# Will this change to a Trainium2 kernel pass its check?

The kernel runs 3 model parts in a row (beit, qwen317, starcoder3) on the 8 cores of one Trainium2 chip. It is written with Tile and Bass and kept as a source tree under src/, which a build step joins into one file. The check builds it, runs it in the instruction-level simulator with the race detector on, and compares the outputs with a reference. The source before the change passes.

## The change

~~~diff
--- a/src/beit/load.py
+++ b/src/beit/load.py
@@ -2,7 +2,7 @@
 from src.beit.config import ORDER, SLOT, TILES
 from src.common.consts import VECS, column
 from src.common.kit import ADD, MUL
-WQKV, BV, TOEP, WO, WUP, FILL, WDOWN, END = 2, 8, 9, 10, 12, 13, 17, 18
+WQKV, BV, TOEP, WO, WUP, FILL, WDOWN, END = 2, 8, 9, 10, 12, 13, 20, 22
 X = (0, 1, 5, 6, 7)
 SEMS = ("b_pre", "b_ga", "b_own")
 OWN = 7 * 16
@@ -27,7 +27,8 @@
     for dst, src in out:
         k.nc.sync.dma_start(out=dst, in_=src).then_inc(k.sem["b_own"], 16)
 def down_load(k):
-    return [(k.sb("b_wdown")[:], rows(k, "beit_w_down"), MIXED)]
+    down = rows(k, "beit_w_down")
+    return [(k.sb("b_wdown")[:, m : m + 2, :], down[:, m : m + 2, :], MIXED) for m in (0, 2)]
 def by_eight(w):
     return w.rearrange("(p j) c -> p j c", j=8)
 def gains(k, engine):
--- a/src/beit/mlp.py
+++ b/src/beit/mlp.py
@@ -33,7 +33,8 @@
     g = int(a >= EARLY)
     t = a - GROUPS[g][0]
     if a == 0:
-        stream.landed(k, nc, load.WDOWN)
+        for n in (0, 1):
+            stream.landed(k, nc, load.WDOWN + n)
         nc.wait_ge(s["o_d"], RESIDUAL + 2 * TILES)
     for n in halves:
         beit, qwen = (("d_ed", "x_ed"), ("d_ea", "x_ea"))[n]
--- a/src/common/mlp.py
+++ b/src/common/mlp.py
@@ -37,7 +37,8 @@
     def part(c, m0, m1):
         for m in range(m0, m1):
             if c == 0 and a == 0:
-                stream.landed(k, nc, M.down_load + m)
+                for p in range(M.down_loads):
+                    stream.landed(k, nc, M.down_load + M.down_loads * m + p)
             bank = FIRST_BANK if c == 0 else 4 + c % 4
             mm = nc.matmul(k.bank(bank), k.sb("m_hid")[:, a, m, :], columns(k.sb(M.down)[:, m, :], M, c), start=m == 0, stop=m == 5)
         if m1 == 6:
--- a/src/common/stream.py
+++ b/src/common/stream.py
@@ -1,16 +1,21 @@
 from src.common.sems import RING
 RUN = 1024
+DEPTH = 3
 def names():
     return [f"ring{n}" for n in range(RING)]
-def issue(k, loads, first, first_short=1 << 30):
+def issue(k, loads, first, beside=False):
     sp = k.nc.sync
     for n, (out, src, credit) in enumerate(loads, first):
-        if n >= RING:
-            sp.wait_ge(k.sem[f"ring{n % RING}"], 16 * (n // RING))
-        long = n >= first_short and len(src.shape) == 2 and src.shape[1] > RUN
+        before = n - (DEPTH if beside else RING)
+        if before >= 0:
+            landed(k, sp, before)
+        long = beside and len(src.shape) == 2 and src.shape[1] > RUN
         for name, count in credit or ():
             sp.wait_ge(k.sem[name], count)
         sp.dma_start(out=out, in_=src, max_dma_last_dim=RUN if long else None).then_inc(k.sem[f"ring{n % RING}"], 16)
 def landed(k, engine, n):
     engine.wait_ge(k.sem[f"ring{n % RING}"], 16 * (n // RING + 1))
+def all_landed(k, engine, n):
+    for m in range(n - RING + 1, n + 1):
+        landed(k, engine, m)
 
--- a/src/qwen/load.py
+++ b/src/qwen/load.py
@@ -2,25 +2,27 @@
 from src.common.kit import MUL
 WQ = FILL
 WKV = WQ + 1
-WO = BEIT_END + 1
-WDOWN = WO + 3
-GATE_UP = (WKV + 2, BEIT_END, WO + 1, WO + 2)
+UP = BEIT_END + 4
+WO = UP + 8
+WDOWN = WO + 2
 END = WDOWN + 6
 SEMS = ("q_small_in", "q_gain")
 def projection(k, name, lo, n, credits):
     return k.sb("q_wqkv")[:, :, lo : lo + n], rows(k, f"qwen317_w_{name}"), credits
-def gate_up(k, n, half, credits):
-    at = slice(half * 8, half * 8 + 8)
+def gate_up(k, n, pair, credits):
+    at = slice(pair * 2, pair * 2 + 2)
     return k.sb("q_wgu")[:, at, n, :], rows(k, f"qwen317_w_{('gate', 'up')[n]}")[:, at, :], credits
 def first_loads(k):
-    out = [projection(k, "q", 0, 256, None), projection(k, "k", 256, 128, None), projection(k, "v", 384, 128, None), gate_up(k, 0, 0, None)]
+    out = [projection(k, "q", 0, 256, None), projection(k, "k", 256, 128, None), projection(k, "v", 384, 128, None)]
+    out += [gate_up(k, 0, t, None) for t in range(4)]
     assert len(out) == BEIT_WDOWN - FILL
     return out
 def loads(k):
-    normed, handed, added, joined = (("h_in1", 16),), (("y_in1", 16), ("ss_in1", 16)), (("o_in0", 16),), (("h2_in0", 16),)
-    out = [gate_up(k, 0, 1, MIXED), (k.sb("q_wo")[:], rows(k, "qwen317_w_o"), normed), gate_up(k, 1, 0, handed), gate_up(k, 1, 1, handed)]
+    handed, added, joined = (("y_in0", 16),), (("o_in0", 16),), (("h2_in0", 16),)
+    out = [gate_up(k, 0, t, MIXED) for t in range(4, 8)] + [gate_up(k, 1, t, handed) for t in range(8)]
+    out += [(k.sb("q_wo")[:, g, :], rows(k, "qwen317_w_o")[:, g, :], handed) for g in range(2)]
     down = rows(k, "qwen317_w_down")
-    out += [(k.sb("q_wdown")[:, m, :], down[:, m, :], (handed, added, joined)[m // 2]) for m in range(6)]
+    out += [(k.sb("q_wdown")[:, m, :], down[:, m, :], added if m < 2 else joined) for m in range(6)]
     assert len(out) == END - BEIT_END
     return out
 def small_sp(k):
--- a/src/qwen/mlp.py
+++ b/src/qwen/mlp.py
@@ -6,13 +6,12 @@
 from src.qwen.config import FT
 class M:
     arrived, gathered, input, tiles, order = "h2_in", "q_h2_all", "q_hx", FT, 0
-    down, down_load, part, recv = "q_wdown", load.WDOWN, "q_part", "q_recv"
+    down, down_load, down_loads, part, recv = "q_wdown", load.WDOWN, 1, "q_part", "q_recv"
     unit, half, first, chunks, blocks, sent = 0, 0, 0, 4, None, 32
 def up_pe(k, u, at=None):
     nc, s, a, c = k.nc.tensor, k.sem, u // CHUNKS, u % CHUNKS
     if u == 0:
-        for n in load.GATE_UP:
-            stream.landed(k, nc, n)
+        stream.all_landed(k, nc, load.WO - 1)
         nc.wait_ge(s["root"], ROOT_QMLP + 1)
     if u >= 2:
         nc.wait_ge(s["m_h"], u - 1)
--- a/src/qwen/oproj.py
+++ b/src/qwen/oproj.py
@@ -9,7 +9,8 @@
 def pe(k, a, c0=0, c1=4):
     nc, s = k.nc.tensor, k.sem
     if a == 0 and c0 == 0:
-        stream.landed(k, nc, load.WO)
+        for n in (0, 1):
+            stream.landed(k, nc, load.WO + n)
     nc.wait_ge(s["q_me"], a + 1)
     if a:
         nc.wait_ge(s["x_ed"], 2)
--- a/src/sections/first.py
+++ b/src/sections/first.py
@@ -148,6 +148,6 @@
     stream.issue(k, q_load.first_loads(k), b_load.FILL)
     q_load.small_sp(k)
     consts.loads(k, k.nc.sync, 2)
-    stream.issue(k, b_load.down_load(k), b_load.WDOWN)
-    stream.issue(k, q_load.loads(k), b_load.END, b_load.END)
+    stream.issue(k, b_load.down_load(k), b_load.WDOWN, True)
+    stream.issue(k, q_load.loads(k), b_load.END, True)
 
--- a/src/sections/second.py
+++ b/src/sections/second.py
@@ -22,8 +22,8 @@
     s_mlp.up_pe(k, 0)
     s_norm.rows_pe(k, 0)
     s_mlp.up_pe(k, 1, {12: lambda: mlp.turn_pe(k, S, 0)})
-    s_mlp.up_pe(k, 2, {4: lambda: s_norm.sum_pe(k, 1), 12: lambda: mlp.turn_pe(k, S, 1), 20: lambda: s_norm.total_pe(k, 1)})
-    mlp.down_pe(k, S, 0)
+    s_mlp.up_pe(k, 2, {12: lambda: mlp.turn_pe(k, S, 1), 16: lambda: s_norm.sum_pe(k, 1)})
+    mlp.down_pe(k, S, 0, {0: lambda: s_norm.total_pe(k, 1)})
     s_norm.rows_pe(k, 1)
 def act(k):
     k.warm("Silu", 3)
@@ -101,7 +101,7 @@
     s_mlp.bias_pool(k, 1)
 def sp(k):
     sp = k.nc.sync
-    stream.issue(k, s_load.loads(k), s_load.WUP, s_load.WUP)
+    stream.issue(k, s_load.loads(k), s_load.WUP, True)
     for name, count in (("m_ed", 7), ("m_ea", 7), ("f_p", 6)):
         sp.wait_ge(k.sem[name], count)
     sp.nop().then_inc(k.sem["end2"], 1)
--- a/src/star/load.py
+++ b/src/star/load.py
@@ -2,24 +2,25 @@
 from src.common.mlp import CHUNKS
 from src.qwen.load import END as QWEN_END
 WUP = QWEN_END
-GROUP = 4
-BUP = WUP + 6
+GROUP, PARTS = 2, 3
+BUP = WUP + 12
 BDOWN = BUP + 1
 WDOWN = BDOWN + 1
-END = WDOWN + 2 * CHUNKS
+END = WDOWN + 2 * CHUNKS * PARTS
 def loads(k):
     out, up = [], rows(k, "starcoder3_w_up")
-    summed, normed, added = (("o_in1", 16), ("x_o", 8), ("p_sent", 32)), (("h2_in1", 16),), (("p_in0", 16),)
-    for n in range(6):
+    for n in range(12):
         at = slice(n * GROUP, (n + 1) * GROUP)
-        out.append((k.sb("s_wup")[:, at, :], up[:, at, :], (summed, summed, normed, normed, normed, added)[n]))
+        out.append((k.sb("s_wup")[:, at, :], up[:, at, :], (("o_in1", 16), ("x_o", 8), ("p_sent", 32))))
     out.append((k.sb("s_bup")[0:1, :], k.ins["starcoder3_b_up"][:].unsqueeze(0), (("m_o", 8),)))
     bias = k.ins["starcoder3_b_down"][:].rearrange("(j c) -> j c", j=8)
     out.append((k.sb("s_bd")[:], bias.unsqueeze(0).to_broadcast([16, 8, 384]), None))
     down = rows(k, "starcoder3_w_down")
-    windows = added, added, (("h3_in0", 16),), (("p_in1", 16),), (("m_u", 6),), None
+    windows = (("p_in0", 16),), (("h3_in0", 16),), (("m_u", 6),)
     for m in range(2 * CHUNKS):
-        out.append((k.sb("s_wdown")[:, m, :], down[:, m, :], windows[m]))
+        for n in range(PARTS):
+            at = slice(n * 1024, (n + 1) * 1024)
+            out.append((k.sb("s_wdown")[:, m, at], down[:, m, at], windows[m // 2]))
     assert len(out) == END - WUP
     return out
 
--- a/src/star/mlp.py
+++ b/src/star/mlp.py
@@ -14,7 +14,7 @@
     return min(n, 1), slice(lo * CHUNK_X, hi * CHUNK_X), BANK[n]
 class M:
     arrived, gathered, input, tiles, order = "h3_in", "s_h_all", "s_hx", FT, 8
-    down, down_load, part, recv = "s_wdown", load.WDOWN, "s_part", "s_recv"
+    down, down_load, down_loads, part, recv = "s_wdown", load.WDOWN, load.PARTS, "s_part", "s_recv"
     unit, half, first, chunks, blocks, sent = 6, 2, 8, 6, BLOCKS, 64
     before = 4
 def order_dve(k, a):
~~~

## Review

The change alters how far loads run ahead on the ring and the load numbering across the beit, qwen and star loads, and credits of the qwen and star loads. Where is each ring semaphore waited on and where are the load numbers used in src/?

~~~text
$ grep -rnE 'landed\(|stream\.|RING|down_load|GATE_UP|WDOWN|down_pe|first_short' src
src/qwen/mlp.py:9:    down, down_load, part, recv = "q_wdown", load.WDOWN, "q_part", "q_recv"
src/qwen/mlp.py:14:        for n in load.GATE_UP:
src/qwen/mlp.py:15:            stream.landed(k, nc, n)
src/qwen/load.py:1:from src.beit.load import END as BEIT_END, FILL, MIXED, WDOWN as BEIT_WDOWN, rows
src/qwen/load.py:6:WDOWN = WO + 3
src/qwen/load.py:7:GATE_UP = (WKV + 2, BEIT_END, WO + 1, WO + 2)
src/qwen/load.py:8:END = WDOWN + 6
src/qwen/load.py:17:    assert len(out) == BEIT_WDOWN - FILL
src/qwen/qkv.py:20:                stream.landed(k, nc, n)
src/qwen/oproj.py:12:        stream.landed(k, nc, load.WO)
src/main.py:31:LOCAL = [*stream.names(), *counts.SEMS, *consts.SEMS, *b_load.SEMS, *b_fold.SEMS, *b_ln1.SEMS, *b_attn.SEMS, *b_oproj.SEMS, *b_mlp.SEMS, *b_tail.SEMS,
src/sections/third.py:10:    mlp.down_pe(k, S, 1)
src/sections/first.py:26:    b_mlp.down_pe(k, 0)
src/sections/first.py:27:    b_mlp.down_pe(k, 1)
src/sections/first.py:30:    b_mlp.down_pe(k, 2)
src/sections/first.py:42:    b_mlp.down_pe(k, 3)
src/sections/first.py:46:    b_mlp.down_pe(k, 4, (0,))
src/sections/first.py:48:    b_mlp.down_pe(k, 4, (1,))
src/sections/first.py:146:    stream.issue(k, b_load.first_loads(k), 0)
src/sections/first.py:148:    stream.issue(k, q_load.first_loads(k), b_load.FILL)
src/sections/first.py:151:    stream.issue(k, b_load.down_load(k), b_load.WDOWN)
src/sections/first.py:152:    stream.issue(k, q_load.loads(k), b_load.END, b_load.END)
src/sections/second.py:17:    mlp.down_pe(k, Q, 0)
src/sections/second.py:21:    mlp.down_pe(k, Q, 1)
src/sections/second.py:26:    mlp.down_pe(k, S, 0)
src/sections/second.py:104:    stream.issue(k, s_load.loads(k), s_load.WUP, s_load.WUP)
src/common/stream.py:1:from src.common.sems import RING
src/common/stream.py:4:    return [f"ring{n}" for n in range(RING)]
src/common/stream.py:5:def issue(k, loads, first, first_short=1 << 30):
src/common/stream.py:8:        if n >= RING:
src/common/stream.py:9:            sp.wait_ge(k.sem[f"ring{n % RING}"], 16 * (n // RING))
src/common/stream.py:10:        long = n >= first_short and len(src.shape) == 2 and src.shape[1] > RUN
src/common/stream.py:13:        sp.dma_start(out=out, in_=src, max_dma_last_dim=RUN if long else None).then_inc(k.sem[f"ring{n % RING}"], 16)
src/common/stream.py:14:def landed(k, engine, n):
src/common/stream.py:15:    engine.wait_ge(k.sem[f"ring{n % RING}"], 16 * (n // RING + 1))
src/common/mlp.py:35:def down_pe(k, M, a, after=None):
src/common/mlp.py:40:                stream.landed(k, nc, M.down_load + m)
src/common/sems.py:1:RING = 6
src/beit/mlp.py:14:        stream.landed(k, nc, load.WUP)
src/beit/mlp.py:31:def down_pe(k, a, halves=(0, 1)):
(54 lines in all)
~~~

Hazard A: a new credit may let a load overwrite bytes that another tile still uses. Where are the weight tiles q_wgu, q_wo, q_wdown, b_wdown, s_wup, s_wdown placed?

~~~text
$ grep -rnE 'q_wgu|q_wo\b|q_wdown|b_wdown|s_wup|s_wdown|s_bup|s_bd\b|q_wqkv' src
src/qwen/mlp.py:9:    down, down_load, part, recv = "q_wdown", load.WDOWN, "q_part", "q_recv"
src/qwen/mlp.py:23:        mm = nc.matmul(k.bank(u % 2), k.sb(f"q_hx{a}")[:, j, :], k.sb("q_wgu")[:, j, :, c * CHUNK : (c + 1) * CHUNK], start=j == 0, stop=j == FT - 1)
src/qwen/plan.py:6:    weights, end = stack(W2, ("q_wqkv", (128, 16, 512), BF), ("q_wo", (128, 2, 2048), BF), ("q_wgu", (128, 16, 2, 768), BF), ("q_wdown", (128, 6, 2048), BF))
src/qwen/load.py:11:    return k.sb("q_wqkv")[:, :, lo : lo + n], rows(k, f"qwen317_w_{name}"), credits
src/qwen/load.py:14:    return k.sb("q_wgu")[:, at, n, :], rows(k, f"qwen317_w_{('gate', 'up')[n]}")[:, at, :], credits
src/qwen/load.py:21:    out = [gate_up(k, 0, 1, MIXED), (k.sb("q_wo")[:], rows(k, "qwen317_w_o"), normed), gate_up(k, 1, 0, handed), gate_up(k, 1, 1, handed)]
src/qwen/load.py:23:    out += [(k.sb("q_wdown")[:, m, :], down[:, m, :], (handed, added, joined)[m // 2]) for m in range(6)]
src/qwen/qkv.py:23:        mm = nc.matmul(k.bank(a), k.sb(f"q_hT{a}")[:, j, :], k.sb("q_wqkv")[:, j, :], start=j == 0, stop=j == FT - 1)
src/qwen/oproj.py:23:            mm = nc.matmul(k.bank(4 + c), k.sb("q_mixT")[:, a, g, :], k.sb("q_wo")[:, g, c * 512 : (c + 1) * 512], start=g == 0, stop=g == 1)
src/sections/third.py:5:USED = ("spread", "ident", "ones", "m_hid", "m_tok", "s_hx1", "s_bup", "s_wup", "s_wdown", "s_part", "s_recv", "s_res", *FIRST_USED)
src/beit/mlp.py:47:            mm = nc.matmul(k.bank(PAIR[a] + n), k.sb(f"b_hidT{g}")[:, m, t * 128 : (t + 1) * 128], k.sb("b_wdown")[:, m, n * 512 : (n + 1) * 512], start=m == 0, stop=m == MT - 1)
src/beit/plan.py:6:                       ("b_wup", (128, 8, 512), BF), ("b_wdown", (128, 4, 1024), BF))
src/beit/load.py:30:    return [(k.sb("b_wdown")[:], rows(k, "beit_w_down"), MIXED)]
src/star/mlp.py:17:    down, down_load, part, recv = "s_wdown", load.WDOWN, "s_part", "s_recv"
src/star/mlp.py:37:    nc.matmul(ps, k.sb("ones")[0:1, :], k.sb("s_bup")[0:1, c * CHUNK : (c + 1) * CHUNK], start=True, stop=False)
src/star/mlp.py:44:        mm = nc.matmul(ps, k.sb(f"s_hx{a}")[:, j, :], k.sb("s_wup")[:, j, c * CHUNK : (c + 1) * CHUNK], start=False, stop=j == FT - 1)
src/star/mlp.py:55:    nc.tensor_tensor(k.sb("s_res")[:, a, :], k.sb("s_xr")[:, a, :], k.sb("s_bd")[:], ADD).then_inc(s["z_b"], 1)
src/star/plan.py:6:    up, end = stack(W1, ("s_wup", (128, 24, 768), BF), ("s_bd", (128, 384), BF), ("s_res", (128, 2, 384), F32),
src/star/plan.py:9:    down, end = stack(W2, ("s_wdown", (128, 6, 3072), BF), ("s_y2", (128, 2, 384), BF))
src/star/plan.py:13:    small, end = stack(ACTS + 58_880, ("s_bup", (1, 768), BF), ("s_t", (128, 2, 256), F32))
src/star/load.py:15:        out.append((k.sb("s_wup")[:, at, :], up[:, at, :], (summed, summed, normed, normed, normed, added)[n]))
src/star/load.py:16:    out.append((k.sb("s_bup")[0:1, :], k.ins["starcoder3_b_up"][:].unsqueeze(0), (("m_o", 8),)))
src/star/load.py:18:    out.append((k.sb("s_bd")[:], bias.unsqueeze(0).to_broadcast([16, 8, 384]), None))
src/star/load.py:22:        out.append((k.sb("s_wdown")[:, m, :], down[:, m, :], windows[m]))
~~~

The first grep printed 40 of its 54 lines, so the users of landed are not all listed; src/common/mlp.py line 35 already takes an argument after. What does src/common/mlp.py do with after, and which tiles and banks does down_pe use?

~~~text
$ cat -n src/common/mlp.py | sed -n '1,78p'
1	from src.common import exchange, stream
2	from src.common.kit import ACT, BF
3	CHUNKS, CHUNK = 3, 256
4	SEMS = ("m_o", "m_u", "m_s", "m_h", "m_t", "m_e", "m_d", "m_ed", "m_ea", "p_sent")
5	REMOTE = ("p_in0", "p_in1", "p_in2", "p_in3", "p_in4", "p_in5")
6	ROWS = [("m_hid", (128, 2, 6, 128), BF), ("m_silu", (128, 2, CHUNK), BF)]
7	FIRST_BANK = 2
8	def order_dve(k, M, a):
9	    nc, s = k.nc.vector, k.sem
10	    nc.wait_ge(s[f"{M.arrived}{a}"], exchange.LANDED)
11	    if not a:
12	        nc.wait_ge(s["d_sent"], 5 * exchange.SENT)
13	    for g in range(M.tiles // 4):
14	        out = k.sb(f"{M.input}{a}")[:, 4 * g : 4 * g + 4, :].rearrange("p j (r q) -> p r j q", q=16)
15	        src = k.sb(f"{M.gathered}{a}")[:, :, 64 * g : 64 * g + 64].rearrange("p r (j q) -> p r j q", q=16)
16	        nc.tensor_copy(out, src).then_inc(s["m_o"], 1)
17	def ordered(k, M, a, j):
18	    if j % 4 == 0:
19	        k.nc.tensor.wait_ge(k.sem["m_o"], M.order + M.tiles // 4 * a + j // 4 + 1)
20	def turn_pe(k, M, u):
21	    nc, s, n, a = k.nc.tensor, k.sem, M.unit + u, u // CHUNKS
22	    nc.wait_ge(s["m_h"], n + 1)
23	    nc.wait_ge(s["m_e"], n)
24	    if u % CHUNKS == 0:
25	        nc.wait_ge(s["m_ed"], (M.first + M.chunks * a) // 2)
26	    for m in range(2):
27	        t = nc.transpose(k.bank_bf(4)[:, m * 128 : (m + 1) * 128], k.sb("m_tok")[:, n % 2, m * 128 : (m + 1) * 128], k.sb("ident")[:])
28	    t.then_inc(s["m_t"], 1)
29	def turn_dve(k, M, u):
30	    nc, s, n, a, c = k.nc.vector, k.sem, M.unit + u, u // CHUNKS, u % CHUNKS
31	    nc.wait_ge(s["m_t"], n + 1)
32	    if c == 0 and M.half:
33	        nc.wait_ge(s["m_d"], M.before * (a + 1))
34	    nc.tensor_copy(k.sb("m_hid")[:, a, 2 * c : 2 * c + 2, :], k.bank_bf(4)[:, 0:CHUNK].rearrange("p (m t) -> p m t", m=2)).then_inc(s["m_e"], 1)
35	def down_pe(k, M, a, after=None):
36	    nc, s, n = k.nc.tensor, k.sem, M.first + M.chunks * a
37	    def part(c, m0, m1):
38	        for m in range(m0, m1):
39	            if c == 0 and a == 0:
40	                stream.landed(k, nc, M.down_load + m)
41	            bank = FIRST_BANK if c == 0 else 4 + c % 4
42	            mm = nc.matmul(k.bank(bank), k.sb("m_hid")[:, a, m, :], columns(k.sb(M.down)[:, m, :], M, c), start=m == 0, stop=m == 5)
43	        if m1 == 6:
44	            mm.then_inc(s["m_d"], 1)
45	            if after and c in after:
46	                after[c]()
47	    if n:
48	        nc.wait_ge(s["m_ed"], n // 2)
49	        nc.wait_ge(s["m_ea"], n // 2)
50	    nc.wait_ge(s["m_e"], M.unit + CHUNKS * a + 2)
51	    for c in (0, 1):
52	        part(c, 0, 4)
53	    turn_pe(k, M, CHUNKS * a + 2)
54	    nc.wait_ge(s["m_e"], M.unit + CHUNKS * (a + 1))
55	    for c in (0, 1):
56	        part(c, 4, 6)
57	    for c in range(2, M.chunks):
58	        if c >= 4:
59	            nc.wait_ge(s["m_ea" if c % 2 else "m_ed"], (n + c - 4) // 2 + 1)
60	        part(c, 0, 6)
61	def columns(w, M, c):
62	    return w.rearrange("p (j c x) -> p c j x", j=M.blocks, x=512 // M.blocks)[:, c] if M.blocks else w[:, c * 512 : (c + 1) * 512]
63	def down_dve(k, M, a):
64	    empty(k, k.nc.vector, M, a, 0)
65	def down_act(k, M, a):
66	    empty(k, k.nc.scalar, M, a, 1)
67	def empty(k, engine, M, a, odd):
68	    s = k.sem
69	    if M.sent:
70	        engine.wait_ge(s["p_sent"], M.sent)
71	    for c in range(odd, M.chunks, 2):
72	        engine.wait_ge(s["m_d"], M.first + M.chunks * a + c + 1)
73	        out, ps = k.sb(M.part)[:, a, c * 512 : (c + 1) * 512], k.bank(4 + c % 4 if c else FIRST_BANK)
74	        if odd:
75	            engine.activation(out, ps, ACT.Copy).then_inc(s["m_ea"], 1)
76	        else:
77	            engine.tensor_copy(out, ps).then_inc(s["m_ed"], 1)
78	def down_pool_pieces(k, M, a, pieces):
~~~

Hazard B: the moved sum_pe and total_pe calls may change a count or PSUM use. What is the order of PE and ACT, and of DVE up to line 80, in src/sections/second.py?

~~~text
$ cat -n src/sections/second.py | sed -n '1,80p'
1	from src.beit import tail as b_tail
2	from src.common import exchange, mlp, stream
3	from src.common.counts import TABLE
4	from src.qwen import mlp as q_mlp
5	from src.qwen import oproj as q_oproj
6	from src.star import load as s_load
7	from src.star import mlp as s_mlp
8	from src.star import norm as s_norm
9	Q, S = q_mlp.M, s_mlp.M
10	def pe(k):
11	    q_mlp.up_pe(k, 0)
12	    q_oproj.sum_pe(k, 1)
13	    b_tail.late_pe(k)
14	    q_mlp.up_pe(k, 1, {8: lambda: mlp.turn_pe(k, Q, 0), 12: lambda: q_oproj.square_pe(k, 1)})
15	    q_mlp.up_pe(k, 2, {4: lambda: b_tail.rows_pe(k), 8: lambda: mlp.turn_pe(k, Q, 1)})
16	    k.nc.tensor.wait_ge(k.sem["t_a"], 5)
17	    mlp.down_pe(k, Q, 0)
18	    q_mlp.up_pe(k, 3)
19	    q_mlp.up_pe(k, 4, {8: lambda: mlp.turn_pe(k, Q, 3)})
20	    q_mlp.up_pe(k, 5, {0: lambda: s_norm.sum_pe(k, 0), 8: lambda: mlp.turn_pe(k, Q, 4), 12: lambda: s_norm.total_pe(k, 0)})
21	    mlp.down_pe(k, Q, 1)
22	    s_mlp.up_pe(k, 0)
23	    s_norm.rows_pe(k, 0)
24	    s_mlp.up_pe(k, 1, {12: lambda: mlp.turn_pe(k, S, 0)})
25	    s_mlp.up_pe(k, 2, {4: lambda: s_norm.sum_pe(k, 1), 12: lambda: mlp.turn_pe(k, S, 1), 20: lambda: s_norm.total_pe(k, 1)})
26	    mlp.down_pe(k, S, 0)
27	    s_norm.rows_pe(k, 1)
28	def act(k):
29	    k.warm("Silu", 3)
30	    q_mlp.up_act(k, 0)
31	    k.table(TABLE)
32	    q_oproj.rows_act(k, 1)
33	    k.warm("Silu", 6)
34	    q_mlp.up_act(k, 1)
35	    b_tail.rows_act(k)
36	    q_mlp.up_act(k, 2)
37	    mlp.down_act(k, Q, 0)
38	    q_mlp.up_act(k, 3)
39	    q_mlp.up_act(k, 4)
40	    s_norm.out_act(k, 0)
41	    k.table(TABLE)
42	    s_norm.root_act(k, 0)
43	    k.warm("Silu", 7)
44	    q_mlp.up_act(k, 5)
45	    mlp.down_act(k, Q, 1)
46	    k.warm("Gelu_apprx_tanh", 4)
47	    s_mlp.up_act(k, 0)
48	    s_norm.rows_act(k, 0)
49	    s_mlp.up_act(k, 1)
50	    s_norm.out_act(k, 1)
51	    k.table(TABLE)
52	    s_norm.root_act(k, 1)
53	    k.warm("Gelu_apprx_tanh", 5)
54	    s_mlp.up_act(k, 2)
55	    mlp.down_act(k, S, 0)
56	    s_norm.rows_act(k, 1)
57	def dve(k):
58	    mlp.order_dve(k, Q, 0)
59	    q_mlp.up_dve(k, 0)
60	    q_oproj.rows_dve(k, 1)
61	    mlp.turn_dve(k, Q, 0)
62	    b_tail.late_dve(k)
63	    q_oproj.norm_dve(k, 1)
64	    for u in (1, 2):
65	        q_mlp.up_dve(k, u)
66	        mlp.turn_dve(k, Q, u)
67	    mlp.down_dve(k, Q, 0)
68	    mlp.order_dve(k, Q, 1)
69	    q_mlp.up_dve(k, 3)
70	    mlp.turn_dve(k, Q, 3)
71	    q_mlp.up_dve(k, 4)
72	    s_norm.out_dve(k, 0)
73	    mlp.turn_dve(k, Q, 4)
74	    s_norm.moments_dve(k, 0)
75	    s_norm.norm_dve(k, 0)
76	    q_mlp.up_dve(k, 5)
77	    mlp.turn_dve(k, Q, 5)
78	    mlp.down_dve(k, Q, 1)
79	    s_mlp.order_dve(k, 0)
80	    s_norm.order_dve(k, 0)
~~~

The second section moves total_pe 1 into down_pe, where src/common/mlp.py line 46 runs it after chunk 0 while chunk 1 holds bank 5 open. Which load numbers and banks does src/star/mlp.py use?

~~~text
$ cat -n src/star/mlp.py | sed -n '1,75p'
1	from src.common import exchange, stream
2	from src.common.consts import column
3	from src.common.kit import ACT, ADD, MUL
4	from src.common.mlp import CHUNK, CHUNKS, ordered
5	from src.star import load
6	from src.star.config import FT, WRAP
7	SEMS = ("z_b", "z_p", "z_y")
8	REMOTE = ("y2_in0", "y2_in1", "y2_in2", "y2_in3")
9	BLOCKS, CHUNK_X = 8, 64
10	PIECES = ((0, 6), (0, 3), (3, 5), (5, 6))
11	BANK = (3, 3, 0, 1)
12	def piece(n):
13	    lo, hi = PIECES[n]
14	    return min(n, 1), slice(lo * CHUNK_X, hi * CHUNK_X), BANK[n]
15	class M:
16	    arrived, gathered, input, tiles, order = "h3_in", "s_h_all", "s_hx", FT, 8
17	    down, down_load, part, recv = "s_wdown", load.WDOWN, "s_part", "s_recv"
18	    unit, half, first, chunks, blocks, sent = 6, 2, 8, 6, BLOCKS, 64
19	    before = 4
20	def order_dve(k, a):
21	    nc, s = k.nc.vector, k.sem
22	    nc.wait_ge(s[f"{M.arrived}{a}"], exchange.LANDED)
23	    if a:
24	        nc.wait_ge(s["p_sent"], M.sent)
25	    for j in range(FT):
26	        out = k.sb(f"{M.input}{a}")[:, j, :].rearrange("p (r q) -> p r q", q=16)
27	        src = k.sb(f"{M.gathered}{a}")[:, :, j % WRAP * 16 : j % WRAP * 16 + 16]
28	        op = nc.tensor_scalar(out, src, column(k, "starcoder3_g_m", j), column(k, "starcoder3_b_m", j), MUL, ADD)
29	        if j % 4 == 3:
30	            op.then_inc(s["m_o"], 1)
31	def up_pe(k, u, at=None):
32	    nc, s, a, c, n = k.nc.tensor, k.sem, u // CHUNKS, u % CHUNKS, M.unit + u
33	    if u == 0:
34	        stream.landed(k, nc, load.BUP)
35	    nc.wait_ge(s["m_h"], n - 1)
36	    ps = k.bank(n % 2)[:, 0:CHUNK]
37	    nc.matmul(ps, k.sb("ones")[0:1, :], k.sb("s_bup")[0:1, c * CHUNK : (c + 1) * CHUNK], start=True, stop=False)
38	    for j in range(FT):
39	        ordered(k, M, a, j)
40	        if u == 0 and j % load.GROUP == 0:
41	            stream.landed(k, nc, load.WUP + j // load.GROUP)
42	        if at and j in at:
43	            at[j]()
44	        mm = nc.matmul(ps, k.sb(f"s_hx{a}")[:, j, :], k.sb("s_wup")[:, j, c * CHUNK : (c + 1) * CHUNK], start=False, stop=j == FT - 1)
45	    mm.then_inc(s["m_u"], 1)
46	def up_act(k, u):
47	    nc, s, n = k.nc.scalar, k.sem, M.unit + u
48	    nc.wait_ge(s["m_u"], n + 1)
49	    nc.wait_ge(s["m_t"], n - 1)
50	    nc.activation(k.sb("m_tok")[:, n % 2, :], k.bank(n % 2)[:, 0:CHUNK], ACT.Gelu_apprx_tanh).then_inc(s["m_h"], 1)
51	def bias_pool(k, a):
52	    nc, s = k.nc.gpsimd, k.sem
53	    stream.landed(k, nc, load.BDOWN)
54	    nc.wait_ge(s["f_rows"], 2 * a + 2)
55	    nc.tensor_tensor(k.sb("s_res")[:, a, :], k.sb("s_xr")[:, a, :], k.sb("s_bd")[:], ADD).then_inc(s["z_b"], 1)
56	def sum_pe(k, n):
57	    nc, s, (a, cols, bank), (lo, hi) = k.nc.tensor, k.sem, piece(n), PIECES[n]
58	    recv = k.sb("s_recv")[:, a, lo * 512 : hi * 512].rearrange("p (c j x) -> p j c x", j=BLOCKS, x=CHUNK_X)
59	    nc.wait_ge(s[f"p_in{2 + n}"], exchange.LANDED)
60	    if n < 2:
61	        nc.wait_ge(*((s["z_y"], 1) if n else (s["f_rows"], 4)))
62	    for j in range(BLOCKS):
63	        mm = nc.matmul(k.bank(bank)[:, 0 : (hi - lo) * CHUNK_X], k.sb("spread")[:, 7 - j : 135 - j], recv[:, j], start=j == 0, stop=j == BLOCKS - 1)
64	    mm.then_inc(s["z_p"], 1)
65	def rows_dve(k, n):
66	    nc, s, (a, cols, bank) = k.nc.vector, k.sem, piece(n)
67	    nc.wait_ge(s["z_b"], a + 1)
68	    nc.wait_ge(s["z_p"], n + 1)
69	    nc.tensor_tensor(k.sb("s_y2")[:, a, cols], k.bank(bank)[:, 0 : cols.stop - cols.start], k.sb("s_res")[:, a, cols], ADD).then_inc(s["z_y"], 1)
70	def rows_pool(k, n):
71	    a, cols, _ = piece(n)
72	    k.nc.gpsimd.wait_ge(k.sem["z_y"], n + 1)
73	    exchange.to_first(k, [(lambda rank: k.sb(f"y2_sb{n}")[:, rank, :], k.sb("s_y2")[:, a, cols])], f"y2_in{n}")
~~~

Which banks, counts and waits does the star norm use on each engine?

~~~text
$ cat -n src/star/norm.py | sed -n '1,80p'
1	from src.common import exchange, rows
2	from src.common.counts import ROOT_STAR, STAT_STAR
3	from src.common.kit import ACT, ADD, FREE, MAX, MUL, SUB
4	from src.star.config import WRAP
5	SEMS = ("f_p", "f_d", "f_sq", "f_x", "f_rows")
6	REMOTE = ("h3_in0", "h3_in1", "y1_in")
7	ROWS, RES = 256, 384
8	def sum_pe(k, a):
9	    nc, s = k.nc.tensor, k.sem
10	    nc.wait_ge(s[f"p_in{a}"], exchange.LANDED)
11	    nc.wait_ge(*((s["f_rows"], 2) if a else (s["root"], ROOT_STAR)))
12	    rows.add_up(k, k.bank(3), k.sb("q_recv")[:, a, :], WRAP).then_inc(s["f_p"], 1)
13	def out_dve(k, a):
14	    nc, s, y1 = k.nc.vector, k.sem, k.sb("q_y1T")[:, a, 0:256]
15	    nc.wait_ge(s["f_p"], 3 * a + 1)
16	    nc.tensor_tensor(y1, k.bank(3)[:, 0:256], k.sb("q_x1T")[:, a, :], ADD).then_inc(s["f_d"], 1)
17	    nc.wait_ge(s["f_d"], 7 * a + 1)
18	    tok = k.sb("r_tok")[:, a, :].rearrange("p (h s q) -> p s h q", h=2, q=16)
19	    halves = y1.rearrange("p (h n q) -> p h q n", h=2, q=16)
20	    nc.tensor_reduce(tok[:, 0, :, :], halves, axis=FREE, op=ADD)
21	    nc.wait_ge(s["f_sq"], a + 1)
22	    nc.tensor_reduce(tok[:, 1, :, :], k.sb("r_sq")[:, a, :].rearrange("p (h q n) -> p h q n", h=2, q=16), axis=FREE, op=ADD).then_inc(s["stat"], 1)
23	def out_act(k, a):
24	    nc, s = k.nc.scalar, k.sem
25	    nc.wait_ge(s["f_d"], 7 * a + 1)
26	    out = k.sb("r_sq")[:, a, :].rearrange("p (h q n) -> p h n q", h=2, q=16)
27	    nc.activation(out, k.sb("q_y1T")[:, a, 0:256].rearrange("p (h n q) -> p h n q", h=2, q=16), ACT.Square).then_inc(s["f_sq"], 1)
28	def order_dve(k, a):
29	    nc, s, y1 = k.nc.vector, k.sem, k.sb("q_y1T")[:, a, :]
30	    nc.tensor_copy(y1[:, 256:384], y1[:, 0:128]).then_inc(s["f_x"], 1)
31	    if a:
32	        nc.wait_ge(s["f_rows"], 2)
33	    nc.tensor_copy(k.sb("s_xa")[:].rearrange("p (t q j) -> p t j q", t=2, q=16), y1[:, 0:256].rearrange("p (j t q) -> p t j q", t=2, q=16))
34	    nc.wait_ge(s["f_x"], 2 * a + 1)
35	    nc.tensor_copy(k.sb("s_xb")[:].rearrange("p (t q j) -> p t j q", t=3, q=16), y1.rearrange("p (j t q) -> p t j q", t=3, q=16)).then_inc(s["f_x"], 1)
36	def rows_pe(k, a):
37	    nc, s, ps = k.nc.tensor, k.sem, k.bank_bf(3)
38	    nc.wait_ge(s["f_x"], 2 * a + 2)
39	    for n in range(5):
40	        src = k.sb("s_xa")[:, n * 128 : (n + 1) * 128] if n < 2 else k.sb("s_xb")[:, (n - 2) * 128 : (n - 1) * 128]
41	        t = nc.transpose(ps[:, n * 128 : (n + 1) * 128], src, k.sb("ident")[:])
42	    t.then_inc(s["f_p"], 1)
43	def total_pe(k, a):
44	    nc, s, tok = k.nc.tensor, k.sem, k.sb("r_tok")[:, a, :]
45	    nc.wait_ge(s["stat"], STAT_STAR + a + 1)
46	    nc.matmul(k.bank(3)[:, 256:288], k.sb("mean2")[:].to_broadcast([128, 128]), tok[:, 0:32], start=True, stop=False)
47	    nc.matmul(k.bank(3)[:, 256:288], k.sb("mean1")[:].to_broadcast([128, 128]), tok[:, 32:64], start=False, stop=True).then_inc(s["f_p"], 1)
48	def rows_act(k, a):
49	    nc, s = k.nc.scalar, k.sem
50	    nc.wait_ge(s["f_p"], 3 * a + 3)
51	    nc.activation(k.sb("q_y1")[:, a, :], k.bank_bf(3)[:, 0:ROWS], ACT.Copy).then_inc(s["f_rows"], 1)
52	    nc.activation(k.sb("s_xr")[:, a, :], k.bank_bf(3)[:, ROWS : ROWS + RES], ACT.Copy).then_inc(s["f_rows"], 1)
53	def rows_pool(k, a):
54	    k.nc.gpsimd.wait_ge(k.sem["f_rows"], 2 * a + 1)
55	    def place(rank):
56	        return k.y1_all[a * 128 + 16 * rank : a * 128 + 16 * rank + 16, :].rearrange("q (j c) -> (q j) c", j=8)
57	    exchange.to_first(k, [(place, k.sb("q_y1")[:, a, :])], "y1_in")
58	def moments_dve(k, a):
59	    nc, s, ps = k.nc.vector, k.sem, k.bank(3)
60	    mean, sq, var = (k.sb("s_mom")[:, a, n * 16 : (n + 1) * 16] for n in range(3))
61	    nc.wait_ge(s["f_p"], 3 * a + 2)
62	    nc.tensor_copy(mean, ps[:, 256:272]).then_inc(s["f_d"], 1)
63	    nc.wait_ge(s["f_d"], 7 * a + 2)
64	    nc.tensor_tensor(sq, mean, mean, MUL).then_inc(s["f_d"], 1)
65	    nc.wait_ge(s["f_d"], 7 * a + 3)
66	    nc.tensor_tensor(var, ps[:, 272:288], sq, SUB).then_inc(s["f_d"], 1)
67	    nc.wait_ge(s["f_d"], 7 * a + 4)
68	    nc.tensor_scalar(var, var, 0.0, 0.0, MAX, ADD).then_inc(s["f_d"], 1)
69	def root_act(k, a):
70	    nc, s = k.nc.scalar, k.sem
71	    nc.wait_ge(s["f_d"], 7 * a + 5)
72	    rows.inverse_root(k, k.sb("r_rs")[:, a, :], k.sb("s_mom")[:, a, 32:48], ROOT_STAR + a - 5, k.sb("eps5")[:])
73	def norm_dve(k, a):
74	    nc, s, rs, y1 = k.nc.vector, k.sem, k.sb("r_rs")[:, a, :], k.sb("q_y1T")[:, a, 0:256]
75	    t, h = k.sb("s_t")[:, a, :], k.sb("s_h")[:, a, :]
76	    nc.tensor_tensor(rows.tiles(t), rows.tiles(y1), rows.each_tile(k.sb("s_mom")[:, a, 0:16], WRAP), SUB).then_inc(s["f_d"], 1)
77	    nc.wait_ge(s["root"], ROOT_STAR + a + 1)
78	    nc.wait_ge(s["f_d"], 7 * a + 6)
79	    nc.tensor_tensor(rows.tiles(h), rows.tiles(t), rows.each_tile(rs, WRAP), MUL).then_inc(s["f_d"], 1)
80	def norm_pool(k, a):
~~~

The up half of q_wgu now takes y_in0 in place of y_in1 and ss_in1, q_wo takes y_in0 in place of h_in1, and rows 0 to 3 of q_wdown move to o_in0 and h2_in0. Where does src/qwen/plan.py place q_wgu, q_wo and q_wdown?

~~~text
$ cat -n src/qwen/plan.py | sed -n '1,50p'
1	from src.common import mlp
2	from src.common.arena import stack
3	from src.common.kit import BF, F32
4	from src.common.layout import ACTS, TAIL, W1, W2
5	def plan():
6	    weights, end = stack(W2, ("q_wqkv", (128, 16, 512), BF), ("q_wo", (128, 2, 2048), BF), ("q_wgu", (128, 16, 2, 768), BF), ("q_wdown", (128, 6, 2048), BF))
7	    assert end == ACTS
8	    early, end = stack(TAIL, ("q_ss", (16, 2), F32), ("q_ss_all", (128, 2), F32), ("q_cs", (128, 2, 2, 64), BF), ("q_gn", (128, 2, 128), BF))
9	    attn, end = stack(W1, ("q_hT0", (128, 16, 128), BF), ("q_hT1", (128, 16, 128), BF), ("q_rope", (128, 2, 3, 2, 64), F32),
10	                      ("q_qk", (128, 2, 3, 128), BF), ("q_qkT", (128, 2, 3, 128), BF), ("q_junk", (128, 3, 128), BF), ("q_v", (128, 2, 128), BF), ("q_p", (128, 2, 2, 256), BF),
11	                      ("q_pT", (128, 2, 4, 128), BF), ("q_small", (128, 64), F32))
12	    assert end <= W1 + 27_136
13	    attn2, _ = stack(W1, ("q_opart", (128, 2, 2048), BF))
14	    attn3, end = stack(ACTS + 45_568, ("b_hg", (128, 2, 256), BF), ("q_mixT", (128, 2, 2, 128), BF))
15	    attn4, end = stack(ACTS + 49_152, ("q_tab", (128, 2, 2, 3, 2, 64), F32))
16	    rows, _ = stack(W2 + 73_728, ("vec_rows2", (128, 128), BF), ("q_gnrow", (1, 256), BF))
17	    wide = [row for name in ("q_h_all", "q_h2_all") for row in stack(ACTS, (f"{name}0", (128, 8, 256), BF))[0] + stack(ACTS + 33_792, (f"{name}1", (128, 8, 256), BF))[0]]
18	    recv, _ = stack(ACTS + 4_096, ("q_recv_o", (128, 2, 2048), BF))
19	    recv2, _ = stack(ACTS + 4_096, ("q_recv", (128, 2, 2048), BF))
20	    inputs = stack(ACTS + 20_480, ("q_hx0", (128, 16, 128), BF))[0] + stack(ACTS + 26_624, ("q_hx1", (128, 16, 128), BF))[0]
21	    tok, _ = stack(TAIL + 64, ("m_tok", (128, 2, 256), BF))
22	    part, _ = stack(ACTS + 12_288, ("q_part", (128, 2, 2048), BF))
23	    acts, end = stack(ACTS + 40_960, ("q_x1T", (128, 2, 256), F32), ("q_h2T", (128, 2, 256), BF), ("q_y1T", (128, 2, 384), BF), ("q_y1", (128, 2, 256), BF),
24	                      *mlp.ROWS, ("r_sq", (128, 2, 256), F32), ("r_g", (128, 2, 256), F32), ("r_tok", (128, 2, 64), F32), ("r_rs", (128, 2, 16), F32),
25	                      ("s_mom", (128, 2, 48), F32), ("s_h", (128, 2, 256), BF))
26	    assert end <= ACTS + 58_880, end - ACTS
27	    return weights + early + attn + attn2 + attn3 + attn4 + rows + recv + recv2 + wide + inputs + tok + part + acts
~~~

Which tiles and offsets does src/star/plan.py give?

~~~text
$ cat -n src/star/plan.py | sed -n '1,50p'
1	from src.common.arena import stack
2	from src.common.kit import BF, F32
3	from src.common.layout import ACTS, W1, W2
4	from src.star import mlp
5	def plan():
6	    up, end = stack(W1, ("s_wup", (128, 24, 768), BF), ("s_bd", (128, 384), BF), ("s_res", (128, 2, 384), F32),
7	                    ("s_xa", (128, 256), BF), ("s_xb", (128, 384), BF), ("s_xr", (128, 2, 384), BF))
8	    assert end <= W2
9	    down, end = stack(W2, ("s_wdown", (128, 6, 3072), BF), ("s_y2", (128, 2, 384), BF))
10	    assert end <= W2 + 61_440
11	    recv, end = stack(W2 + 86_016, ("s_recv", (128, 2, 3072), BF))
12	    assert end == ACTS
13	    small, end = stack(ACTS + 58_880, ("s_bup", (1, 768), BF), ("s_t", (128, 2, 256), F32))
14	    assert end <= ACTS + 63_360
15	    outs, end = stack(W2 + 73_728, *((f"y2_sb{n}", (128, 8, (hi - lo) * mlp.CHUNK_X), BF) for n, (lo, hi) in enumerate(mlp.PIECES)))
16	    assert end <= W2 + 86_016
17	    part, end = stack(W2 + 61_440, ("s_part", (128, 2, 3072), BF))
18	    assert end == W2 + 73_728
19	    wide, _ = stack(ACTS + 20_480, ("s_h_all0", (128, 8, 256), BF), ("s_h_all1", (128, 8, 256), BF))
20	    inputs = stack(ACTS, ("s_hx0", (128, 24, 128), BF))[0] + stack(ACTS + 12_288, ("s_hx1", (128, 24, 128), BF))[0]
21	    return up + down + recv + small + outs + part + wide + inputs
~~~

Total_pe 1 after chunk 0 of down_pe follows turn_pe of unit 2, which waits for m_h 9 from up_act 2. Hazard B is likely a cycle: root_act 1 on ACT stands before up_act 2. What do the vector and pool orders show of moments_dve 1?

~~~text
$ cat -n src/sections/second.py | sed -n '80,112p'
80	    s_norm.order_dve(k, 0)
81	    mlp.turn_dve(k, S, 0)
82	    s_norm.out_dve(k, 1)
83	    mlp.turn_dve(k, S, 1)
84	    s_norm.moments_dve(k, 1)
85	    s_norm.norm_dve(k, 1)
86	    mlp.turn_dve(k, S, 2)
87	    mlp.down_dve(k, S, 0)
88	    s_norm.order_dve(k, 1)
89	    s_mlp.order_dve(k, 1)
90	def pool(k):
91	    q_oproj.norm_pool(k, 1)
92	    b_tail.rows_pool(k)
93	    mlp.down_pool(k, Q, 0)
94	    s_norm.norm_pool(k, 0)
95	    mlp.down_pool(k, Q, 1)
96	    s_norm.rows_pool(k, 0)
97	    s_mlp.bias_pool(k, 0)
98	    s_norm.norm_pool(k, 1)
99	    mlp.down_pool(k, S, 0)
100	    s_norm.rows_pool(k, 1)
101	    s_mlp.bias_pool(k, 1)
102	def sp(k):
103	    sp = k.nc.sync
104	    stream.issue(k, s_load.loads(k), s_load.WUP, s_load.WUP)
105	    for name, count in (("m_ed", 7), ("m_ea", 7), ("f_p", 6)):
106	        sp.wait_ge(k.sem[name], count)
107	    sp.nop().then_inc(k.sem["end2"], 1)
108	    exchange.first_waits(k, sp, {"y0_in": 5, "y1_in": 2})
109	    sp.nop().then_inc(k.sem["end2"], 1)
~~~

For the same cycle, the complete sets of increments matter. Which lines increment or wait for f_p, f_d, m_h and stat, or name STAT_STAR and ROOT_STAR, across src/?

~~~text
$ grep -rnE '"f_p"|"f_d"|"m_h"|"stat"|STAT_STAR|ROOT_STAR' src
src/qwen/mlp.py:18:        nc.wait_ge(s["m_h"], u - 1)
src/qwen/mlp.py:29:        nc.wait_ge(s["m_h"], u - 1)
src/qwen/mlp.py:36:    nc.tensor_tensor(k.sb("m_tok")[:, u % 2, :], k.bank(u % 2)[:, CHUNK : 2 * CHUNK], k.sb("m_silu")[:, u % 2, :], MUL).then_inc(s["m_h"], 1)
src/qwen/oproj.py:47:    nc.wait_ge(s["stat"], STAT_QMLP + a + 1)
src/qwen/oproj.py:58:    nc.tensor_reduce(k.sb("r_tok")[:, a, 0:16], k.sb("r_sq")[:, a, :].rearrange("p (q n) -> p q n", q=16), axis=FREE, op=ADD).then_inc(s["stat"], 1)
src/sections/second.py:105:    for name, count in (("m_ed", 7), ("m_ea", 7), ("f_p", 6)):
src/common/mlp.py:4:SEMS = ("m_o", "m_u", "m_s", "m_h", "m_t", "m_e", "m_d", "m_ed", "m_ea", "p_sent")
src/common/mlp.py:22:    nc.wait_ge(s["m_h"], n + 1)
src/common/counts.py:1:SEMS = ("ln", "root", "flip", "stat", "sent", "first_sent", "end2", "end3", "end4", "end5", "end6")
src/common/counts.py:2:ROOT_LN1, ROOT_LN2, ROOT_QIN, ROOT_QK, ROOT_QMLP, ROOT_STAR = 0, 5, (6, 8), (7, 9), 10, 12
src/common/counts.py:3:STAT_LN1, STAT_LN2, STAT_QMLP, STAT_STAR = 0, 5, 6, 8
src/beit/ln1.py:16:            nc.bn_aggr(out=mv[:, i, :], in_=bn[:, i, :, :]).then_inc(s["stat"], 1)
src/beit/ln1.py:46:            nc.wait_ge(s["stat"], STAT_LN1 + i + 1)
src/beit/oproj.py:62:    nc.bn_aggr(out=mv[:, 0, :], in_=bn[:, 0:2, :, :].rearrange("p a b c -> p (a b) c")).then_inc(s["stat"], 1)
src/beit/oproj.py:88:    nc.wait_ge(s["stat"], STAT_LN2 + 1)
src/star/norm.py:2:from src.common.counts import ROOT_STAR, STAT_STAR
src/star/norm.py:5:SEMS = ("f_p", "f_d", "f_sq", "f_x", "f_rows")
src/star/norm.py:11:    nc.wait_ge(*((s["f_rows"], 2) if a else (s["root"], ROOT_STAR)))
src/star/norm.py:12:    rows.add_up(k, k.bank(3), k.sb("q_recv")[:, a, :], WRAP).then_inc(s["f_p"], 1)
src/star/norm.py:15:    nc.wait_ge(s["f_p"], 3 * a + 1)
src/star/norm.py:16:    nc.tensor_tensor(y1, k.bank(3)[:, 0:256], k.sb("q_x1T")[:, a, :], ADD).then_inc(s["f_d"], 1)
src/star/norm.py:17:    nc.wait_ge(s["f_d"], 7 * a + 1)
src/star/norm.py:22:    nc.tensor_reduce(tok[:, 1, :, :], k.sb("r_sq")[:, a, :].rearrange("p (h q n) -> p h q n", h=2, q=16), axis=FREE, op=ADD).then_inc(s["stat"], 1)
src/star/norm.py:25:    nc.wait_ge(s["f_d"], 7 * a + 1)
src/star/norm.py:42:    t.then_inc(s["f_p"], 1)
src/star/norm.py:45:    nc.wait_ge(s["stat"], STAT_STAR + a + 1)
src/star/norm.py:47:    nc.matmul(k.bank(3)[:, 256:288], k.sb("mean1")[:].to_broadcast([128, 128]), tok[:, 32:64], start=False, stop=True).then_inc(s["f_p"], 1)
src/star/norm.py:50:    nc.wait_ge(s["f_p"], 3 * a + 3)
src/star/norm.py:61:    nc.wait_ge(s["f_p"], 3 * a + 2)
src/star/norm.py:62:    nc.tensor_copy(mean, ps[:, 256:272]).then_inc(s["f_d"], 1)
src/star/norm.py:63:    nc.wait_ge(s["f_d"], 7 * a + 2)
src/star/norm.py:64:    nc.tensor_tensor(sq, mean, mean, MUL).then_inc(s["f_d"], 1)
src/star/norm.py:65:    nc.wait_ge(s["f_d"], 7 * a + 3)
src/star/norm.py:66:    nc.tensor_tensor(var, ps[:, 272:288], sq, SUB).then_inc(s["f_d"], 1)
src/star/norm.py:67:    nc.wait_ge(s["f_d"], 7 * a + 4)
src/star/norm.py:68:    nc.tensor_scalar(var, var, 0.0, 0.0, MAX, ADD).then_inc(s["f_d"], 1)
src/star/norm.py:71:    nc.wait_ge(s["f_d"], 7 * a + 5)
src/star/norm.py:72:    rows.inverse_root(k, k.sb("r_rs")[:, a, :], k.sb("s_mom")[:, a, 32:48], ROOT_STAR + a - 5, k.sb("eps5")[:])
src/star/norm.py:76:    nc.tensor_tensor(rows.tiles(t), rows.tiles(y1), rows.each_tile(k.sb("s_mom")[:, a, 0:16], WRAP), SUB).then_inc(s["f_d"], 1)
src/star/norm.py:77:    nc.wait_ge(s["root"], ROOT_STAR + a + 1)
(45 lines in all)
~~~

Early star loads now reach W1 bytes 12288 to 36864 once o_in1, x_o and p_sent are met. Which code still reads the tiles of that range, such as q_small, q_v, q_p and q_pT?

~~~text
$ grep -rnE 'q_small"|q_pT"|q_p"|q_v"|q_rope"|q_junk"|q_qkT"|q_qk"|q_hT|"x_o"|"a_in"|p_sent' src
src/qwen/attn.py:12:        t = nc.transpose(k.bank_bf(2)[:, h * 128 : (h + 1) * 128], k.sb("q_qk")[:, a, h, :], k.sb("ident")[:])
src/qwen/attn.py:15:    nc, s, qkT = k.nc.tensor, k.sem, k.sb("q_qkT")
src/qwen/attn.py:34:            t = nc.transpose(k.bank_bf(4)[:, at : at + 128], k.sb("q_p")[:, a, g, c * 128 : (c + 1) * 128], k.sb("ident")[:])
src/qwen/attn.py:39:    nc.wait_ge(s["q_v"], a + 1)
src/qwen/attn.py:44:            mm = nc.matmul(k.bank(5)[:, g * 128 : (g + 1) * 128], k.sb("q_v")[:, c, :], k.sb("q_pT")[:, a, g * (a + 1) + c, :], start=c == 0, stop=c == a)
src/qwen/attn.py:49:    nc.tensor_copy(k.sb("q_qkT")[:, a, :, :], k.bank_bf(2)[:, 0:384].rearrange("p (h t) -> p h t", h=3)).then_inc(s["q_td"], 1)
src/qwen/attn.py:50:    small = k.sb("q_small")
src/qwen/attn.py:53:    nc, s, small = k.nc.vector, k.sem, k.sb("q_small")
src/qwen/attn.py:61:    nc, s, small = k.nc.scalar, k.sem, k.sb("q_small")
src/qwen/attn.py:65:        nc.activation(k.sb("q_p")[:, a, g, 0 : 128 * (a + 1)], k.bank(3)[:, g * 256 : g * 256 + 128 * (a + 1)], ACT.Exp, bias=small[:, MX + n : MX + n + 1],
src/qwen/attn.py:68:    nc, s, small = k.nc.vector, k.sem, k.sb("q_small")
src/qwen/attn.py:74:        p = k.sb("q_p")[:, a, g, 0 : 128 * (a + 1)]
src/qwen/attn.py:79:    nc.tensor_copy(k.sb("q_pT")[:, a, 0:n, :], k.bank_bf(4)[:, 0 : n * 128].rearrange("p (n t) -> p n t", n=n)).then_inc(s["q_pe"], 1)
src/qwen/plan.py:9:    attn, end = stack(W1, ("q_hT0", (128, 16, 128), BF), ("q_hT1", (128, 16, 128), BF), ("q_rope", (128, 2, 3, 2, 64), F32),
src/qwen/plan.py:10:                      ("q_qk", (128, 2, 3, 128), BF), ("q_qkT", (128, 2, 3, 128), BF), ("q_junk", (128, 3, 128), BF), ("q_v", (128, 2, 128), BF), ("q_p", (128, 2, 2, 256), BF),
src/qwen/plan.py:11:                      ("q_pT", (128, 2, 4, 128), BF), ("q_small", (128, 64), F32))
src/qwen/qkv.py:6:SEMS = ("q_gd", "q_qkv", "q_v", "q_sq", "q_r2", "q_rot")
src/qwen/qkv.py:12:        out = k.sb(f"q_hT{a}")[:, 4 * g : 4 * g + 4, :].rearrange("p j (r q) -> p r j q", q=16)
src/qwen/qkv.py:23:        mm = nc.matmul(k.bank(a), k.sb(f"q_hT{a}")[:, j, :], k.sb("q_wqkv")[:, j, :], start=j == 0, stop=j == FT - 1)
src/qwen/qkv.py:27:    nc, s, small = k.nc.scalar, k.sem, k.sb("q_small")
src/qwen/qkv.py:31:    nc, s, small = k.nc.vector, k.sem, k.sb("q_small")
src/qwen/qkv.py:36:    nc, s, rope, tab, qk = k.nc.vector, k.sem, k.sb("q_rope"), k.sb("q_tab"), k.sb("q_qk")
src/qwen/qkv.py:45:    nc, s, small = k.nc.scalar, k.sem, k.sb("q_small")
src/qwen/qkv.py:48:        nc.activation(k.sb("q_junk")[:, h, :], k.bank(a)[:, h * DH : (h + 1) * DH], ACT.Square,
src/qwen/qkv.py:53:    nc.activation(k.sb("q_v")[:, a, :], k.bank(a)[:, 3 * DH : 4 * DH], ACT.Copy, scale=small[:, RS + a : RS + a + 1]).then_inc(s["q_v"], 1)
src/qwen/qkv.py:55:    nc, s, small, qk = k.nc.vector, k.sem, k.sb("q_small"), k.sb("q_qk")
src/qwen/oproj.py:7:SEMS = ("x_o", "x_ed", "x_ea", "x_p", "x_d", "x_sq")
src/qwen/oproj.py:24:        mm.then_inc(s["x_o"], 1)
src/qwen/oproj.py:27:        k.nc.vector.wait_ge(k.sem["x_o"], 4 * a + c + 1)
src/qwen/oproj.py:31:        k.nc.scalar.wait_ge(k.sem["x_o"], 4 * a + c + 1)
src/qwen/oproj.py:37:    exchange.scatter(k, k.sb("q_recv_o")[:, a, :], k.sb("q_opart")[:, a, :], "R (S q) c -> S (R q) c", f"o_in{a}", "p_sent")
src/qwen/oproj.py:43:    nc.wait_ge(*((s["q_ex"], 4) if a else (s["q_v"], 1)))
src/sections/fourth.py:6:SENDS = {"a_sent": 5, "h_sent": 2, "d_sent": 5, "y_sent": 4, "p_sent": 8, "sent": 4}
src/common/mlp.py:4:SEMS = ("m_o", "m_u", "m_s", "m_h", "m_t", "m_e", "m_d", "m_ed", "m_ea", "p_sent")
src/common/mlp.py:70:        engine.wait_ge(s["p_sent"], M.sent)
src/common/mlp.py:84:        exchange.scatter(k, k.sb(M.recv)[:, a, at], k.sb(M.part)[:, a, at], "R (S q) c -> S (R q) c", landed, "p_sent")
src/common/mlp.py:89:    exchange.scatter(k, k.sb(M.recv)[:, a, :], k.sb(M.part)[:, a, :], "R (S q) c -> S (R q) c", f"p_in{M.half + a}", "p_sent")
src/beit/attn.py:7:REMOTE = ("a_in",)
src/beit/attn.py:82:        exchange.scatter(k, k.sb("b_mixo")[a * 16 : (a + 1) * 16, :], k.sb("b_mix")[:, a, :], "R (S q) f -> S q (R f)", "a_in", "a_sent")
src/beit/load.py:9:MIXED = (("a_in", 80),)
(43 lines in all)
~~~

The cycle holds on the printed lines: f_d 12 needs f_p 5, which total_pe 1 gives. Whether the kernel runs its engines in written order decides the cycle. In what order do lines 38 to 90 of src/main.py write the engine sections?

~~~text
$ cat -n src/main.py | sed -n '30,90p'
30	    return spec
31	LOCAL = [*stream.names(), *counts.SEMS, *consts.SEMS, *b_load.SEMS, *b_fold.SEMS, *b_ln1.SEMS, *b_attn.SEMS, *b_oproj.SEMS, *b_mlp.SEMS, *b_tail.SEMS,
32	         *q_load.SEMS, *q_qkv.SEMS, *q_attn.SEMS, *q_oproj.SEMS, *mlp.SEMS, *s_norm.SEMS, *s_mlp.SEMS]
33	REMOTE = [*b_attn.REMOTE, *b_oproj.REMOTE, *b_mlp.REMOTE, *b_tail.REMOTE, *q_oproj.REMOTE, *mlp.REMOTE, *s_norm.REMOTE, *s_mlp.REMOTE]
34	def store(k, n):
35	    a, cols, _ = s_mlp.piece(n)
36	    out = k.outs[2][a * 128 : (a + 1) * 128, :].rearrange("(r q) (j c) -> (q j) r c", q=16, j=8)
37	    k.nc.sync.dma_start(out=out[:, :, cols], in_=k.sb(f"y2_sb{n}")[:])
38	def tile_stack_beit_qwen317_starcoder3_kernel(tc, ins, outs):
39	    nc = tc.nc
40	    base = -(-nc.sbuf_base // 32) * 32
41	    with nc.sbuf_tensor([128, arena.SIZE], mybir.dt.uint8) as slab:
42	        plan = arena.Arena(nc, slab, base, arena.psum_tensor(nc))
43	        rows, end = arena.stack(CONSTS, *consts.rows())
44	        assert end <= W1, end
45	        for part in (rows, b_plan.plan(), q_plan.plan(), s_plan.plan()):
46	            plan.place(part)
47	        k = Kit(tc, ins, outs, plan)
48	        k.y0_all = nc.dram_tensor("y0_all", [640, 1024], BF)
49	        k.y1_all = nc.dram_tensor("y1_all", [256, 2048], BF)
50	        k.sem = sems.take(tc, LOCAL, REMOTE)
51	        used = [n for n in plan.tensors if n not in (*third.FIRST_USED, *fourth.FIRST_USED)]
52	        end2, end3, end4, end5, end6 = (k.sem[f"end{n}"] for n in (2, 3, 4, 5, 6))
53	        with tc.tile_critical(name="layers", done={(end2, 1): k.memory(used), (end2, 2): [k.y0_all[:, :], k.y1_all[:, :]]}):
54	            first.sp(k)
55	            second.sp(k)
56	            first.pe(k)
57	            second.pe(k)
58	            first.act(k)
59	            second.act(k)
60	            first.dve(k)
61	            second.dve(k)
62	            first.pool(k)
63	            second.pool(k)
64	        rank = nc.partition_id([mybir.EngineType.SP, mybir.EngineType.Activation])
65	        with tc.If(rank == 0):
66	            nc.sync.dma_start(out=outs[0][:, :], in_=k.y0_all[:, :], max_dma_last_dim=1024)
67	            nc.sync.dma_start(out=outs[1][:, :], in_=k.y1_all[:, :], max_dma_last_dim=1024)
68	        early = [n for n in third.USED if n != "y2_sb0"]
69	        with tc.tile_critical(name="third", done={(end5, 1): k.memory(early), (end3, 1): [k.sb("y2_sb0")[:]]}):
70	            third.sp(k)
71	            third.pe(k)
72	            third.act(k)
73	            third.dve(k)
74	            third.pool(k)
75	        with tc.If(rank == 0):
76	            store(k, 0)
77	        pieces = {(end4, m + 1): [k.sb(name)[:]] for m, name in enumerate(fourth.FIRST_USED)}
78	        with tc.tile_critical(name="last", done=pieces | {(end6, 1): k.memory(fourth.USED)}):
79	            fourth.run(k)
80	        with tc.If(rank == 0):
81	            for n in fourth.PIECES:
82	                store(k, n)
~~~

Main.py lines 53 to 63 write SP, PE, ACT, DVE and POOL code by section into one critical section, so each engine likely keeps its written order. Does the check stop in a deadlock?

## Verdict

1. The change splits loads, issues load n after n-3 lands where issue is called with beside=True, changes credits, and moves sum_pe and total_pe.
2. Memory: the qwen weight tiles lie in W2 (src/qwen/plan.py line 6). q_wdown's credits are later or equal. s_wup (W1 to W1+36864) now loads after o_in1, x_o 8 and p_sent 32; q_small and the other attention tiles there likely have ended, but not all readers were opened. s_wdown rows 4 and 5 wait for m_u 6 before overwriting q_wgu. Hazard A is likely closed.
3. The move of total_pe 1 weighs most. Before, it ran inside s_mlp.up_pe 2 at j=20. Now common/mlp.py line 46 calls it once part(0, 4, 6) ends, behind turn_pe at line 53.
4. That turn_pe is unit 2, n = 6+2 = 8: it waits for m_h 9, given by s_mlp.up_act 2 (star/mlp.py line 50).
5. ACT runs root_act 1 (second.py line 52) before up_act 2 (line 54). root_act 1 waits for f_d 7+5 = 12, from moments_dve 1, which waits for f_p 3+2 = 5.
6. f_p 5 follows sum, total and rows of half 0, then sum 1 and total_pe 1. rows_pe 1 stands later on PE. So PE waits for ACT, ACT for DVE and DVE for PE: deadlock.

Forecast: deadlock.

## The check

~~~text
tile_stack_beit_qwen317_starcoder3.py: 37 modules, 1798 lines
E   concourse.bass_interp.DeadlockException: Deadlock detected!
Core 2 deadlocked waiting for Sem202 (f_d), sem=8 is_ge 14 in I-3981
Core 2 deadlocked waiting for Sem198 (m_ed), sem=4 is_ge 7 in I-475
Core 2 deadlocked waiting for Sem201 (f_p), sem=4 is_ge 5 in I-2801
Core 2 deadlocked waiting for Sem202 (f_d), sem=8 is_ge 12 in I-2346
Core 2 deadlocked waiting for Sem194 (m_h), sem=8 is_ge 9 in I-2027
(cores stuck: [0, 1, 2, 3, 4, 5, 6, 7]; every core's waits and its program are in check.log)
1 failed
~~~

## Finding the cause

The run stopped in a deadlock with f_p at 4 against 5, f_d at 8 against 12 and m_h at 8 against 9. These are the waits named before. The open question is whether total_pe 1, moved ahead of down_pe, ends the cycle and whether the ring change of loads 20 to 22 shows a race.

The change moved s_norm.total_pe 1 from s_mlp.up_pe 2 into the after table of mlp.down_pe(k, S, 0) in src/sections/second.py. In src/common/mlp.py that entry runs when part(0, 4, 6) ends, which is behind turn_pe of unit 2 at line 54. That turn_pe waits for m_h 9, given by s_mlp.up_act 2. On ACT, s_norm.root_act 1 stands ahead of up_act 2 and waits for f_d 12. DVE gives f_d 12 in moments_dve 1, which waits for f_p 5. The fifth f_p increment is the one of total_pe 1 itself, so PE, ACT and DVE wait in a circle.

~~~diff
--- a/src/sections/second.py
+++ b/src/sections/second.py
@@ -23,7 +23,8 @@
     s_norm.rows_pe(k, 0)
     s_mlp.up_pe(k, 1, {12: lambda: mlp.turn_pe(k, S, 0)})
     s_mlp.up_pe(k, 2, {12: lambda: mlp.turn_pe(k, S, 1), 16: lambda: s_norm.sum_pe(k, 1)})
-    mlp.down_pe(k, S, 0, {0: lambda: s_norm.total_pe(k, 1)})
+    s_norm.total_pe(k, 1)
+    mlp.down_pe(k, S, 0)
     s_norm.rows_pe(k, 1)
 def act(k):
     k.warm("Silu", 3)
~~~

The kernel likely passes: total_pe 1 needs the second stat increment of the star norm, which out_dve 1 and out_act 1 give without up_act 2. The less certain part is ring2 to ring4, where loads 20 to 22 follow loads 14 to 16 without a direct wait.

~~~text
tile_stack_beit_qwen317_starcoder3.py: 37 modules, 1799 lines
Relative error of output 0 in the simulator: 3.366e-03
Relative error of output 1 in the simulator: 4.792e-03
Relative error of output 2 in the simulator: 5.425e-03
1 passed
~~~

## Why

The change moved s_norm.total_pe 1 from s_mlp.up_pe 2 into mlp.down_pe(k, S, 0), behind the turn_pe of unit 2 (src/common/mlp.py, line 54). That turn_pe waits for m_h 9 from up_act 2; on ACT, root_act 1 stands before up_act 2 and waits for f_d 12; moments_dve 1, which gives it, waits for f_p 5, the increment of total_pe 1. The failed run printed m_h 8 against 9, f_d 8 against 12 and f_p 4 against 5. With only total_pe 1 placed before down_pe and the rest of the change kept, the check passed. In this kernel, total_pe 1 behind the turn_pe of unit 2 deadlocked; ahead of it, inside up_pe 2 as in the source before or right after up_pe 2 as in the patch, it passed.

Read before the verdict: src/common/mlp.py:1-78, src/sections/second.py:1-80, src/star/mlp.py:1-75, src/star/norm.py:1-80, src/qwen/plan.py:1-50, src/star/plan.py:1-50, src/sections/second.py:80-112, src/main.py:30-90.
